# Will this change to a Trainium2 kernel pass its check?

The kernel runs 3 model parts in a row (dcn, ernie, nllbd) on the 8 cores of one Trainium2 chip. It is written with Tile and Bass and kept as a source tree under src/, which a build step joins into one file. The check builds it, runs it in the instruction-level simulator with the race detector on, and compares the outputs with a reference. The source before the change passes.

## The change

~~~diff
--- a/src/ernie/plan.py
+++ b/src/ernie/plan.py
@@ -8,9 +8,9 @@
             ("w_k", "dcn", "a_mlp", [128, 8, 128], BF),
             ("w_v", "dcn", "a_mlp", [128, 8, 128], BF),
             ("w_o", "a_qkv", "n_mlp", [128, 2, 1024], BF),
-            ("w_gate", "a_qkv", "b_mlp", [128, 8, 384], BF),
-            ("w_up", "a_qkv", "b_mlp", [128, 8, 384], BF),
-            ("w_down", "a_qkv", "b_down", [128, 3, 1024], BF),
+            ("w_gate", "a_qkv", "end", [128, 8, 384], BF),
+            ("w_up", "a_qkv", "end", [128, 8, 384], BF),
+            ("w_down", "a_qkv", "end", [128, 3, 1024], BF),
         ),
         (
             KEEP,
@@ -65,9 +65,9 @@
         ),
         (
             at(30),
-            ("y1A", "a_down", "b_o", [128, 8, 32], BF),
+            ("y1A", "a_down", "end", [128, 8, 32], BF),
             ("odd", "a_down", "a_down", [128, 8, 16], BF),
-            ("rows1A", "a_down", "b_o", [32, 1024], BF),
+            ("rows1A", "a_down", "end", [32, 1024], BF),
         ),
     )
 def wave_b():
--- a/src/ernie/project.py
+++ b/src/ernie/project.py
@@ -18,7 +18,7 @@
         squared.append(s.DVE.mark(nc.vector.tensor_tensor(half(sq, 0), half(y, 0), half(y, 0), MUL)))
         squared.append(s.ACT.mark(nc.scalar.activation(half(sq, 1), half(y, 1), F.Square)))
         t = sq[:, :, :].rearrange("p (q h) (c n) -> p q h c n", h=2, c=4)
-        warm(k, bank, 20 if w.name == "A" else 4)
+        warm(k, bank, 12 if w.name == "A" else 4)
         for kk in range(8):
             s.wait(k.pe, squared[kk // 4])
             mm = nc.tensor.matmul(shape(bank[:, :T], w), lhsT=k["mean1024"][:, :], rhs=t[:, :, kk // 4, kk % 4, :], start=kk == 0, stop=kk == 7)
--- a/src/schedule.py
+++ b/src/schedule.py
@@ -13,7 +13,7 @@
 from src.nllbd import plan as nllbd_plan
 from src.nllbd import weights as nllbd_weights
 from src.nllbd.config import V
-STAGES = "start dcn a_qkv a_attn a_e a_o a_mlp a_down n_self n_cross n_mlp b_o b_mlp b_down end".split()
+STAGES = "start dcn a_qkv a_attn a_e a_o a_mlp a_down n_self n_cross n_mlp end".split()
 TOTAL = 207 * 1024
 TABLES = "natural_log_exp_and_others"
 def open_kernel(tc, ins, outs):
@@ -104,7 +104,7 @@
     with exchange.gather(k, mixed, "a0") as send:
         attend.attend(k, "cross", k["n_ck"], values, 384, k.column["nllbd_b_cv"], (0, 1), False, lambda: beside("x1"))
         send(k["n_mix"][:, :])
-    beside("open_h h2 send_h fu rB1")
+    beside("open_h h2 send_h fu rB1 rB2")
     for _ in exchange.on_root(k):
         output.store_e(k, root0)
         k.sp.dma_start(k.outs[1][0:256, :].rearrange("(r t) f -> r t f", r=8), root1[:, :, :])
@@ -123,10 +123,9 @@
     with exchange.gather(k, root, "a0") as send:
         nllbd_mlp.finish(k, (0, 1))
         send(k["y2rows"][:, :])
-    beside("open_dx d0 d1 d2 send_dx open_dy d3 d4 send_dy rB2 rB3")
+    beside("open_dx d0 rB3 d1 d2 send_dx open_dy d3 d4 send_dy")
     nllbd_mlp.order(k)
     k.sp.dma_start(k.outs[2][:, :], k["y2out"][:, :])
-    k.at("b_o")
     k.at("end")
 def vectors(k):
     with k.section("turn v1", "side", ["ident"]) as s:
~~~

## Review

The diff drops the stages b_o, b_mlp and b_down and the k.at("b_o") mark, moves the piece rB2 earlier in src/schedule.py, and lengthens several lifetimes in src/ernie/plan.py. Starting from the diff's hunks in src/schedule.py: in which order do the stages, gathers and side pieces run there, and who calls k.at?

~~~text
$ cat -n src/schedule.py | sed -n '14,93p'
14	from src.nllbd import weights as nllbd_weights
15	from src.nllbd.config import V
16	STAGES = "start dcn a_qkv a_attn a_e a_o a_mlp a_down n_self n_cross n_mlp b_o b_mlp b_down end".split()
17	TOTAL = 207 * 1024
18	TABLES = "natural_log_exp_and_others"
19	def open_kernel(tc, ins, outs):
20	    constants, end = consts.plan(203 * 1024, 158 * 1024, "start", "end")
21	    tables = []
22	    for name, wide, rows_at, turned in (("v0", 4, 162, "dcn"), ("v1", 4, 140, "a_down"), ("v2", 1, 141, "a_down")):
23	        table, end = columns.plan(end, name, wide, rows_at * 1024, turned)
24	        tables.append(table)
25	    return Kernel(tc, ins, outs, Arena(tc, [dcn_plan.plan(), ernie_plan.plan(), nllbd_plan.plan(), constants, *tables], STAGES, TOTAL))
26	def stream_on(k, stream):
27	    stream.issue("ernie", weights.others(k), 2)
28	    stream.issue("nllbd", [nllbd_weights.loads(k, name) for name in ("n_qkv", "n_cq", "n_o", "n_co", "n_up", "n_down")], 1)
29	def between(k, stream, sums):
30	    k.at("a_qkv")
31	    weights.fold(k, ["w_k", "w_v"], "ernie_g_a")
32	    with exchange.gather(k, k["y_allB"][:, :, :], "b") as send:
33	        memory.turn(k, (6, 7))
34	        vectors(k)
35	        output.join_rest(k, sums)
36	        own_tokens(k, stream.rank, A)
37	        stream_on(k, stream)
38	        project.scales(k, A, k.bank(3))
39	        output.add_rest(k, (4, 5))
40	        send(flat(k["yB"]))
41	    project.wave_a(k, A)
42	    project.values(k, A, k.bank(0))
43	    k.at("a_attn")
44	    attend_a.weights(k, A)
45	    memory.project(k, (6, 7))
46	def ernie(k, stream, beside):
47	    with exchange.swap(k, k["partsA"][:, :, :], "a1") as send:
48	        attend_a.mix(k, A)
49	        share.all_of(k, A, "mix W_o A", "w_o", k["mixA"], (0, 1, 2, 3))
50	        send(heads(k["shareA"]))
51	    k.at("a_e")
52	    root0 = k.nc.dram_tensor("root0", [8, 64, 512], BF)
53	    with exchange.to_root(k, [root0[:, :, :]], "r0") as send:
54	        output.rows_of_e(k, k.bank(4))
55	        send([k["rowsE"][:, :]])
56	    k.at("a_o")
57	    beside("p0 scales p1 rA0")
58	    with exchange.gather(k, k["h2_allA"][:, :, :], "a0") as send:
59	        tokens.out_residual(k, A, k.bank(0))
60	        beside("p2")
61	        tokens.out_norm(k, A, k.bank(1))
62	        send(flat(k["h2A"]))
63	    k.at("a_mlp")
64	    beside("fg p3")
65	    with exchange.swap(k, k["partsA"][:, :, :], "a1") as send:
66	        for m in range(3):
67	            both = k.bank(m)
68	            mlp.products(k, A, m, both[:, :256], both[:, 256:])
69	            mlp.activate(k, A, m, both[:, :256], both[:, 256:])
70	        k.act.preload_act_table_set(TABLES)
71	        share.all_of(k, A, "hid W_down A", "w_down", k["hidA"], (3, 0, 1, 2))
72	        send(heads(k["shareA"]))
73	    k.at("a_down")
74	    beside("turns fq s0 s1 s2 rA1")
75	    with exchange.gather(k, k["x3_all"][:, :, :], "a0") as send:
76	        tokens.down_residual(k, A, k.bank(0))
77	        send(flat(k["odd"]))
78	    beside("s3 s4")
79	    root1 = k.nc.dram_tensor("root1A", [8, 32, 1024], BF)
80	    with exchange.to_root(k, [root1[:, :, :]], "r1a") as send:
81	        tokens.rows(k, A, k.bank(1))
82	        send([k["rows1A"][:, :]])
83	    beside("s5 s6 s7 rA2")
84	    return root0, root1
85	def nllbd(k, beside, root0, root1):
86	    mixed, b_v = k["n_mix_all"][:, :, :], k["n_bias"][:, V : V + 1]
87	    k.at("n_self")
88	    state.start(k)
89	    state.centred(k, "xn0", 0, gathered=True)
90	    beside("s8 s9")
91	    attend.own(k, (0, 1, 3))
92	    state.add_bias(k, "xn0", "nllbd_b_o")
93	    with exchange.gather(k, mixed, "a1") as send:
~~~

The diff shows the hunks at lines 104 and 123 of src/schedule.py only in part. Starting from these hunks: what runs between the two places where rB2 is named before and after the change, and where do k.at and the end stage stand relative to the last side pieces?

~~~text
$ cat -n src/schedule.py | sed -n '94,160p'
94	        attend.attend(k, "self", k["n_k"], [k["n_v"][:, :]], 96, b_v, (0, 1), True, lambda: beside("s10"))
95	        send(k["n_mix"][:, :])
96	    beside("open_ox o0 o1 o2 send_ox open_oy o3 o4 send_oy rA3")
97	    state.project(k, "xn0", "xn1", "n_o", (0, 1))
98	    state.centred(k, "xn1", 0)
99	    k.at("n_cross")
100	    beside("fc rB0")
101	    attend.cross_query(k, (3, 1))
102	    state.add_bias(k, "xn1", "nllbd_b_co")
103	    values = [k["n_cv"][:, i, :] for i in range(3)]
104	    with exchange.gather(k, mixed, "a0") as send:
105	        attend.attend(k, "cross", k["n_ck"], values, 384, k.column["nllbd_b_cv"], (0, 1), False, lambda: beside("x1"))
106	        send(k["n_mix"][:, :])
107	    beside("open_h h2 send_h fu rB1")
108	    for _ in exchange.on_root(k):
109	        output.store_e(k, root0)
110	        k.sp.dma_start(k.outs[1][0:256, :].rearrange("(r t) f -> r t f", r=8), root1[:, :, :])
111	    state.project(k, "xn1", "xn0", "n_co", (0, 1))
112	    k.at("n_mlp")
113	    state.centred(k, "xn0", 0)
114	    beside("g0")
115	    with exchange.swap(k, k["n_parts"][:, :, :], "a1") as send:
116	        nllbd_mlp.up(k, (0, 3, 1))
117	        state.add_bias(k, "xn0", "nllbd_b_down")
118	        beside("u0 g1 a0")
119	        nllbd_mlp.share(k, "xn0", (0, 1))
120	        send(k["n_part"][:, :, :])
121	    beside("u1 g2 a1 u2 a2")
122	    root = k["root2"][:, :, :]
123	    with exchange.gather(k, root, "a0") as send:
124	        nllbd_mlp.finish(k, (0, 1))
125	        send(k["y2rows"][:, :])
126	    beside("open_dx d0 d1 d2 send_dx open_dy d3 d4 send_dy rB2 rB3")
127	    nllbd_mlp.order(k)
128	    k.sp.dma_start(k.outs[2][:, :], k["y2out"][:, :])
129	    k.at("b_o")
130	    k.at("end")
131	def vectors(k):
132	    with k.section("turn v1", "side", ["ident"]) as s:
133	        s.wait(k.pe, columns.turn(k, s, "v1", k.bank(3)))
134	        columns.turn(k, s, "v2", k.bank(3))
135	    attend.clear(k)
136	def other_pieces(k):
137	    folds = {"fc": "n_cq", "fq": "n_qkv", "fu": "n_up"}
138	    pieces = {piece: lambda name=name: nllbd_weights.fold(k, name, k.bank(3)) for piece, name in folds.items()}
139	    pieces["fg"] = lambda: weights.fold(k, ["w_gate", "w_up"], "ernie_g_m")
140	    return pieces
141	def finish(k, beside):
142	    root = k["root1B"][:, :, :]
143	    with exchange.to_root(k, [root], "r1b", lambda dst, r: dst[r % 2 * 64 : r % 2 * 64 + 64, r // 2, :]) as send:
144	        beside("y1")
145	        send([k["rows1B"][:, :]])
146	    for _ in exchange.on_root(k):
147	        k.sp.dma_start(k.outs[1][256:768, :].rearrange("(r t) f -> t r f", t=128), root)
148	def run(tc, ins, outs):
149	    k = open_kernel(tc, ins, outs)
150	    with tc.manual_schedule():
151	        stream = Stream(k)
152	        k.act.preload_act_table_set(TABLES)
153	        with exchange.gather(k, k["y_allA"][:, :, :], "a0") as send:
154	            sums = layers.run(k, stream)
155	            send(flat(k["yA"]))
156	        between(k, stream, sums)
157	        pieces = wave_b.pieces(k, stream.rank) | other_pieces(k)
158	        def beside(names):
159	            for name in names.split():
160	                pieces.pop(name.replace("_", " "))()
~~~

The diff changes the last stage of w_gate, w_up, w_down, y1A and rows1A in src/ernie/plan.py. Starting from that file: which offsets do these tiles have, and which other tiles of wave_a and wave_b share their regions?

~~~text
$ cat -n src/ernie/plan.py | sed -n '1,80p'
1	from src.common.arena import BF, F32, KB, blocks
2	W, B_WORK, A_WORK, KEEP = 64 * KB, 94 * KB, 142 * KB, 175 * KB
3	def weights():
4	    return blocks(
5	        (
6	            W,
7	            ("w_q", "dcn", "a_mlp", [128, 8, 256], BF),
8	            ("w_k", "dcn", "a_mlp", [128, 8, 128], BF),
9	            ("w_v", "dcn", "a_mlp", [128, 8, 128], BF),
10	            ("w_o", "a_qkv", "n_mlp", [128, 2, 1024], BF),
11	            ("w_gate", "a_qkv", "b_mlp", [128, 8, 384], BF),
12	            ("w_up", "a_qkv", "b_mlp", [128, 8, 384], BF),
13	            ("w_down", "a_qkv", "b_down", [128, 3, 1024], BF),
14	        ),
15	        (
16	            KEEP,
17	            ("tab", "dcn", "a_o", [128, 2, 768], BF),
18	            ("y_allA", "start", "n_self", [128, 8, 256], BF),
19	            ("y_allB", "a_qkv", "end", [128, 8, 512], BF),
20	        ),
21	        (A_WORK, ("turn_rows", "start", "dcn", [128, 2, 6, 64], BF), ("turn_dup", "start", "dcn", [128, 2, 6, 64, 2], BF)),
22	        (198 * KB, *((f"rows0_{i}", "a_o", "end", [128, 1024], BF) for i in range(2))),
23	        (
24	            0,
25	            ("root1B", "end", "end", [128, 4, 1024], BF),
26	        ),
27	    )
28	def wave_a():
29	    at = lambda kb: A_WORK + int(kb * KB)
30	    return blocks(
31	        (
32	            at(0),
33	            ("kA", "a_qkv", "n_self", [128, 256], BF),
34	            ("vA", "a_qkv", "n_self", [128, 2, 128], BF),
35	            ("qA", "a_qkv", "a_attn", [128, 2, 256], BF),
36	            ("x0A", "a_qkv", "a_o", [128, 8, 32], BF),
37	            ("x1A", "a_o", "a_down", [128, 8, 32], F32),
38	            ("partsA", "a_attn", "a_down", [128, 8, 256], BF),
39	            ("h2_allA", "a_o", "a_mlp", [128, 8, 256], BF),
40	        ),
41	        (
42	            at(12),
43	            ("sq_yA", "a_qkv", "a_qkv", [128, 8, 256], BF),
44	            ("rstdA", "a_qkv", "a_qkv", [128, 256], F32),
45	            ("csA", "a_qkv", "a_qkv", [128, 2, 256], BF),
46	            ("rawA", "a_qkv", "a_qkv", [128, 3, 256], BF),
47	            ("vTA", "a_qkv", "a_qkv", [128, 256], BF),
48	            ("prodA", "a_qkv", "a_qkv", [128, 6, 256], BF),
49	        ),
50	        (
51	            at(12),
52	            ("pA", "a_attn", "a_attn", [128, 768], BF),
53	            ("pTA", "a_attn", "a_attn", [128, 768], BF),
54	            ("statA", "a_attn", "a_attn", [128, 2, 4], F32),
55	            ("mixA", "a_attn", "a_attn", [128, 2, 256], BF),
56	        ),
57	        (
58	            at(17),
59	            ("shareA", "a_attn", "a_mlp", [128, 8, 8, 32], BF),
60	            ("sqA", "a_o", "a_o", [128, 8, 32], BF),
61	            ("rA", "a_o", "a_o", [128, 32], F32),
62	            ("h2A", "a_o", "a_o", [128, 8, 32], BF),
63	            *((f"{n}A{i}", "a_mlp", "a_mlp", [128, 256], F32) for n in ("th", "g") for i in range(2)),
64	            ("hidA", "a_mlp", "a_mlp", [128, 3, 256], BF),
65	        ),
66	        (
67	            at(30),
68	            ("y1A", "a_down", "b_o", [128, 8, 32], BF),
69	            ("odd", "a_down", "a_down", [128, 8, 16], BF),
70	            ("rows1A", "a_down", "b_o", [32, 1024], BF),
71	        ),
72	    )
73	def wave_b():
74	    at = lambda kb: B_WORK + int(kb * KB)
75	    return blocks(
76	        (at(0), ("sq_yB", "a_o", "a_o", [128, 8, 512], BF)),
77	        (at(0), *((f"shareB{i}", "n_self", "n_mlp", [128, 8, 4, 64], BF) for i in range(2))),
78	        (
79	            at(8),
80	            ("rstdB", "a_o", "a_down", [128, 512], F32),
~~~

The diff removes the stage names b_o, b_mlp and b_down from STAGES and removes one k.at mark, but plan files elsewhere may still name them. Starting from those names: which lines of src/ still mention them, and which lines call at( or use STAGES, TOTAL, or the piece names rB1, rB2 and rB3?

~~~text
$ grep -rnE 'b_o"|b_mlp|b_down|STAGES|TOTAL|rB[0-9]|def at\(|k\.at\(|def beside|def warm' src
src/ernie/plan.py:11:            ("w_gate", "a_qkv", "b_mlp", [128, 8, 384], BF),
src/ernie/plan.py:12:            ("w_up", "a_qkv", "b_mlp", [128, 8, 384], BF),
src/ernie/plan.py:13:            ("w_down", "a_qkv", "b_down", [128, 3, 1024], BF),
src/ernie/plan.py:68:            ("y1A", "a_down", "b_o", [128, 8, 32], BF),
src/ernie/plan.py:70:            ("rows1A", "a_down", "b_o", [32, 1024], BF),
src/nllbd/config.py:5:SHARED = ["nllbd_" + n for n in ("g_a", "b_a", "b_o", "g_c", "b_c", "b_co", "g_m", "b_m", "b_down")]
src/schedule.py:16:STAGES = "start dcn a_qkv a_attn a_e a_o a_mlp a_down n_self n_cross n_mlp b_o b_mlp b_down end".split()
src/schedule.py:17:TOTAL = 207 * 1024
src/schedule.py:25:    return Kernel(tc, ins, outs, Arena(tc, [dcn_plan.plan(), ernie_plan.plan(), nllbd_plan.plan(), constants, *tables], STAGES, TOTAL))
src/schedule.py:30:    k.at("a_qkv")
src/schedule.py:43:    k.at("a_attn")
src/schedule.py:51:    k.at("a_e")
src/schedule.py:56:    k.at("a_o")
src/schedule.py:63:    k.at("a_mlp")
src/schedule.py:73:    k.at("a_down")
src/schedule.py:87:    k.at("n_self")
src/schedule.py:92:    state.add_bias(k, "xn0", "nllbd_b_o")
src/schedule.py:99:    k.at("n_cross")
src/schedule.py:100:    beside("fc rB0")
src/schedule.py:107:    beside("open_h h2 send_h fu rB1")
src/schedule.py:112:    k.at("n_mlp")
src/schedule.py:117:        state.add_bias(k, "xn0", "nllbd_b_down")
src/schedule.py:126:    beside("open_dx d0 d1 d2 send_dx open_dy d3 d4 send_dy rB2 rB3")
src/schedule.py:129:    k.at("b_o")
src/schedule.py:130:    k.at("end")
src/schedule.py:158:        def beside(names):
src/dcn/layers.py:67:    k.at("dcn")
src/common/warm.py:1:def warm(k, bank, n, wide=4):
src/common/arena.py:19:    def at(self, stage):
src/common/kernel.py:15:    def at(self, stage):
~~~

The grep shows the removed stages named in STAGES, in k.at("b_o") and in five lines of src/ernie/plan.py, which the diff replaces; dcn, nllbd and the tables do not name them. Open hazards: a tile lifetime to end that overlaps root1B or others, rB2 opened between n_cross gather and root1 store, and bank sharing. From k.at and TOTAL: how does src/common/arena.py place and free tiles?

~~~text
$ cat -n src/common/arena.py | sed -n '1,75p'
1	from math import prod
2	from concourse import mybir
3	BF, F32 = mybir.dt.bfloat16, mybir.dt.float32
4	KB = 1024
5	SIZE = {BF: 2, F32: 4}
6	class Arena:
7	    def __init__(self, tc, plans, stages, total):
8	        self.nc, self.stage = tc.nc, {s: i for i, s in enumerate(stages)}
9	        self.base = -(-self.nc.sbuf_base // 32) * 32
10	        self.guard = self.nc.sbuf_tensor("arena", [128, total], mybir.dt.uint8)
11	        self.guard.__enter__()
12	        self.plan, self.placed, self.total = {}, {}, total
13	        for plan in plans:
14	            for name, entry in plan.items():
15	                assert name not in self.plan, name
16	                self.plan[name] = entry
17	        self.check()
18	        self.banks, self.now = {}, 0
19	    def at(self, stage):
20	        assert self.stage[stage] >= self.now, stage
21	        self.now = self.stage[stage]
22	    def span(self, name):
23	        first, last, offset, shape, dtype = self.plan[name]
24	        return self.stage[first], self.stage[last], offset, offset + prod(shape[1:]) * SIZE[dtype]
25	    def check(self):
26	        spans = sorted(((self.span(n), n) for n in self.plan), key=lambda x: x[0][2])
27	        for i, ((a0, a1, lo, hi), name) in enumerate(spans):
28	            assert lo % 32 == 0 and hi <= self.total, (name, lo, hi)
29	            for (b0, b1, low, _), other in spans[i + 1 :]:
30	                if low >= hi:
31	                    break
32	                assert a1 < b0 or b1 < a0, f"{name} and {other} share bytes from {low} in stages {max(a0, b0)}..{min(a1, b1)}"
33	    def __getitem__(self, name):
34	        first, last = self.span(name)[:2]
35	        assert first <= self.now <= last, f"{name} is used in stage {list(self.stage)[self.now]}"
36	        if name not in self.placed:
37	            _, _, offset, shape, dtype = self.plan[name]
38	            self.placed[name] = self.nc.alloc_sbuf_tensor_at(name, shape, dtype, offset=self.base + offset)
39	        return self.placed[name]
40	    def pair(self, i):
41	        if not self.banks:
42	            for name in (0, 1, 2, 3, 4, 6):
43	                self.banks[name] = self.nc.alloc_psum_tensor(f"bank{name}", [128, 512 if name < 4 else 1024], F32)
44	        return self.banks[i][:, :]
45	    def bank(self, i):
46	        at = 512 * (i % 2)
47	        return self.pair(i) if i < 4 else self.pair(i - i % 2)[:, at : at + 512]
48	    def close(self):
49	        self.guard.__exit__(None, None, None)
50	def follow(offset, *entries):
51	    plan = {}
52	    for name, first, last, shape, dtype in entries:
53	        plan[name] = (first, last, offset, shape, dtype)
54	        offset += -(-prod(shape[1:]) * SIZE[dtype] // 32) * 32
55	    return plan, offset
56	def blocks(*all_blocks):
57	    plan = {}
58	    for offset, *entries in all_blocks:
59	        plan |= follow(offset, *entries)[0]
60	    return plan
~~~

Arena.check in src/common/arena.py lines 25-32 refuses any two tiles whose bytes and stage spans both overlap, and __getitem__ checks the stage at use; so lengthened spans can be refused. From wave_b in src/ernie/plan.py, named at line 73: which tiles of wave_b lie at 76 to 94 KB or 172 to 175 KB, and until which stage do they live?

~~~text
$ cat -n src/ernie/plan.py | sed -n '73,140p'
73	def wave_b():
74	    at = lambda kb: B_WORK + int(kb * KB)
75	    return blocks(
76	        (at(0), ("sq_yB", "a_o", "a_o", [128, 8, 512], BF)),
77	        (at(0), *((f"shareB{i}", "n_self", "n_mlp", [128, 8, 4, 64], BF) for i in range(2))),
78	        (
79	            at(8),
80	            ("rstdB", "a_o", "a_down", [128, 512], F32),
81	            ("csB", "a_o", "a_down", [128, 2, 512], BF),
82	            *((f"rawB{i}", "a_o", "a_down", [128, 512], BF) for i in range(3)),
83	            ("prodB", "a_o", "a_down", [128, 2, 512], BF),
84	        ),
85	        (at(8), *((f"partsB{i}", "n_self", "end", [128, 8, 256], BF) for i in range(2))),
86	        (
87	            at(21),
88	            ("qB", "a_qkv", "n_self", [128, 2, 512], BF),
89	            ("kB", "a_qkv", "n_self", [128, 512], BF),
90	            ("vTB", "a_o", "a_down", [128, 512], BF),
91	            ("vB", "a_qkv", "n_self", [128, 4, 128], BF),
92	            ("x0B", "a_o", "n_cross", [128, 8, 64], BF),
93	            *((name, "a_mlp", "n_self", [128, 768], BF) for name in ("pB0", "pB1", "pB2", "pTB0", "pTB1")),
94	            *((f"statB{i}", "a_mlp", "n_self", [128, 2], F32) for i in range(3)),
95	            ("mixB", "a_mlp", "n_self", [128, 2, 512], BF),
96	        ),
97	        (
98	            at(36),
99	            ("h2_allB", "n_cross", "n_mlp", [128, 8, 512], BF),
100	            ("x1B", "n_cross", "end", [128, 8, 64], F32),
101	            ("sqB", "n_cross", "n_cross", [128, 8, 64], BF),
102	            ("rB", "n_cross", "n_cross", [128, 64], F32),
103	        ),
104	        (
105	            at(21),
106	            ("h2B", "n_cross", "n_cross", [128, 8, 64], BF),
107	        ),
108	        (at(27), *((f"{n}B{i}", "n_mlp", "n_mlp", [128, 512], F32) for n in ("th", "g") for i in range(2))),
109	        (at(22), ("hidB", "n_cross", "n_mlp", [128, 3, 512], BF)),
110	        (at(16), ("y1B", "end", "end", [128, 8, 64], BF), ("rows1B", "end", "end", [64, 1024], BF)),
111	    )
112	def plan():
113	    return weights() | wave_a() | wave_b()
~~~

Of wave_b, the tiles that begin in end are y1B and rows1B at 94+16 = 110 KB; with root1B at 0 KB they stay below or above 76-94 KB and 172 KB, so ernie_plan opens no overlap among tiles. From nllbd_plan in line 25 of src/schedule.py: which tiles of src/nllbd/plan.py live in end, and at which offsets?

~~~text
$ cat -n src/nllbd/plan.py | sed -n '1,75p'
1	from src.common.arena import BF, F32, KB, blocks
2	STATE = [128, 8, 96]
3	def plan():
4	    return blocks(
5	        (
6	            0,
7	            ("n_cq", "a_qkv", "n_cross", [128, 1, 8, 128], BF),
8	            ("n_qkv", "a_qkv", "n_self", [128, 3, 8, 128], BF),
9	            ("n_o", "a_qkv", "n_self", [128, 8, 1024], BF),
10	            ("n_co", "a_qkv", "n_cross", [128, 8, 1024], BF),
11	            ("n_up", "a_qkv", "n_mlp", [128, 8, 512], BF),
12	            ("n_down", "a_qkv", "n_mlp", [128, 4, 1024], BF),
13	        ),
14	        (
15	            190 * KB,
16	            ("mem_rows", "dcn", "a_qkv", [128, 3, 1024], BF),
17	        ),
18	        (165 * KB, ("n_kv", "dcn", "a_attn", [128, 2, 8, 128], BF)),
19	        (169 * KB, ("memT", "a_qkv", "a_attn", [128, 8, 384], BF)),
20	        (
21	            196 * KB,
22	            ("n_ck", "a_qkv", "n_cross", [128, 384], BF),
23	            ("n_cv", "a_qkv", "n_cross", [128, 3, 128], BF),
24	            ("n_bias", "a_down", "n_mlp", [128, 8], F32),
25	            ("n_q", "a_qkv", "n_cross", [128, 2, 96], BF),
26	        ),
27	        (
28	            155 * KB,
29	            ("xn0", "n_self", "n_mlp", STATE, F32),
30	            ("xn1", "n_self", "n_mlp", STATE, F32),
31	            ("n_cent", "n_self", "n_mlp", STATE, BF),
32	            ("n_t", "n_self", "n_mlp", [128, 4, 96], F32),
33	            ("n_vT", "n_self", "n_self", [128, 96], BF),
34	            ("n_xb", "n_self", "n_mlp", STATE, BF),
35	            ("n_sq", "n_self", "n_mlp", STATE, BF),
36	        ),
37	        (
38	            60 * KB,
39	            ("x3_all", "a_down", "n_mlp", [128, 8, 128], BF),
40	            ("n_mix_all", "a_down", "n_cross", [128, 8, 96], BF),
41	        ),
42	        (
43	            167 * KB + 512,
44	            ("n_p", "n_self", "n_cross", [96, 2, 384], BF),
45	            ("n_pT", "n_self", "n_cross", [128, 6, 96], BF),
46	            ("n_k", "n_self", "n_self", [128, 96], BF),
47	            ("n_v", "n_self", "n_self", [96, 128], BF),
48	            ("n_stat", "n_self", "n_cross", [96, 4], F32),
49	            ("n_mix", "n_self", "n_cross", [128, 96], BF),
50	            ("n_r", "n_self", "n_mlp", [128, 96], F32),
51	        ),
52	        (
53	            144 * KB,
54	            ("n_parts", "n_mlp", "n_mlp", STATE, BF),
55	            ("n_hid", "n_mlp", "n_mlp", [128, 4, 96], BF),
56	            ("n_part", "n_mlp", "n_mlp", STATE, BF),
57	            ("y2T", "n_mlp", "n_mlp", [128, 96], BF),
58	            ("y2rows", "n_mlp", "n_mlp", [96, 128], BF),
59	            ("root2", "n_mlp", "end", [96, 8, 128], BF),
60	            ("y2out", "n_mlp", "end", [96, 1024], BF),
61	        ),
62	    )
~~~

In src/nllbd/plan.py the tiles that last into end are root2 and y2out at 144 KB and above, all begun in n_mlp, so none newly meets 76-94 KB or 172 KB. Open now: rB2 in stage n_cross, where banks and rows may be shared. From pieces in wave_b: where are the pieces, their r steps and the rows0_ tiles defined and used?

~~~text
$ grep -rnE 'rows0_|"rA|"rB|f"r\{|pieces\[|def (pieces|store_e|rows_of_e|warm|order|finish|on_root|to_root|store|dcn_rows|emit|plan)\(|rest\(|warm\(' src
src/ernie/tokens.py:9:    warm(k, bank, 3)
src/ernie/mlp.py:15:            warm(k, k.bank(0), 4)
src/ernie/project.py:21:        warm(k, bank, 20 if w.name == "A" else 4)
src/ernie/project.py:113:            warm(k, bank, 4)
src/ernie/wave_b.py:51:        pieces[f"g{m}"] = lambda m=m: mlp.products(k, B, m, banks(m)[0], None)
src/ernie/wave_b.py:52:        pieces[f"u{m}"] = lambda m=m: mlp.products(k, B, m, None, banks(m)[1])
src/ernie/wave_b.py:53:        pieces[f"a{m}"] = lambda m=m: mlp.activate(k, B, m, *banks(m))
src/ernie/wave_b.py:57:    return {f"r{wave.name}{pair}": one(wave, pair) for wave in (A, B) for pair in range(4)}
src/ernie/wave_b.py:61:def pieces(k, rank):
src/ernie/plan.py:22:        (198 * KB, *((f"rows0_{i}", "a_o", "end", [128, 1024], BF) for i in range(2))),
src/ernie/plan.py:61:            ("rA", "a_o", "a_o", [128, 32], F32),
src/ernie/plan.py:102:            ("rB", "n_cross", "n_cross", [128, 64], F32),
src/ernie/plan.py:112:def plan():
src/ernie/attend_b.py:35:                warm(k, k.bank(2)[:, at : at + 128], 8, 1)
src/nllbd/mlp.py:13:        warm(k, k.bank(banks[2]), 5)
src/nllbd/mlp.py:54:def finish(k, banks):
src/nllbd/mlp.py:69:def order(k):
src/nllbd/plan.py:3:def plan():
src/nllbd/attend.py:32:        warm(k, second, 5)
src/nllbd/attend.py:58:        warm(k, k.bank(banks[1]), 5)
src/nllbd/attend.py:93:        warm(k, k.bank(banks[0]), 3)
src/schedule.py:35:        output.join_rest(k, sums)
src/schedule.py:39:        output.add_rest(k, (4, 5))
src/schedule.py:139:    pieces["fg"] = lambda: weights.fold(k, ["w_gate", "w_up"], "ernie_g_m")
src/schedule.py:141:def finish(k, beside):
src/dcn/output.py:13:def join_rest(k, arrived):
src/dcn/output.py:16:def add_rest(k, banks):
src/dcn/output.py:25:def rows_of_e(k, bank):
src/dcn/output.py:36:def store_e(k, root):
src/dcn/output.py:41:    nc, y, rows, n = k.nc, k["y_all" + wave.name], k[f"rows0_{slot}"], wave.pair
src/dcn/plan.py:4:def plan():
src/common/warm.py:1:def warm(k, bank, n, wide=4):
src/common/consts.py:12:def plan(offset, raw, first, last):
src/common/columns.py:2:def plan(offset, table, wide, rows_at, turned):
src/common/exchange.py:46:def to_root(k, dsts, stream, slot=lambda dst, r: dst[r]):
src/common/exchange.py:57:def on_root(k):
~~~

The grep shows the r pieces made by one(wave, pair) at src/ernie/wave_b.py:57, and rows0_{slot} used at src/dcn/output.py:41 with y_all of the wave. From that line: what does the row-writing function read, which engines and banks does it take, and what guards the reuse of slot 0 and 1?

~~~text
$ cat -n src/dcn/output.py | sed -n '10,60p'
10	        mark = s.DVE.mark(k.nc.vector.scalar_tensor_tensor(k[name][:, c, :], source, k["bias_sum"][:, c : c + 1], k["tmp"][:, c, ts], ADD, ADD))
11	    s.done(mark, k[name])
12	    return mark
13	def join_rest(k, arrived):
14	    with k.section("y0 rest", reads=["eps5", "v0_cols"]) as s:
15	        s.done(norm.join(k, s, "R", [*arrived, norm.gain(k, s, "R")]), *(k[n] for n in ("tmp", "half_g", "xf0", "xf1", "rstd0", "statR_own", "statR_oth")))
16	def add_rest(k, banks):
17	    with k.section("y0 B and E") as s:
18	        for name in ("yB", "yE"):
19	            mark = added(k, s, name, banks)
20	        s.done(mark, k["tmp"], k["bias_sum"], *(k.bank(b) for b in banks))
21	def in_order(t):
22	    return t.rearrange("t (h c p) -> t h p c", c=4, p=128)
23	def by_feature(t):
24	    return t.rearrange("t (h p c) -> t h p c", p=128, c=4)
25	def rows_of_e(k, bank):
26	    nc, y = k.nc, k["yE"]
27	    with k.section("rows E", reads=["ident"]) as s:
28	        out = bank.bitcast(BF)
29	        for c in range(4):
30	            t = nc.tensor.transpose(out[:64, c * 128 : c * 128 + 128], y[:, c, :], k["ident"][:, :])
31	        turned = s.PE.mark(t)
32	        s.wait(k.act, turned)
33	        copied = s.ACT.mark(nc.scalar.copy(by_feature(k["rowsE"][:, :]), in_order(out[:64, :512])))
34	        s.done(turned, y)
35	        s.done(copied, bank, k["rowsE"])
36	def store_e(k, root):
37	    for half in range(2):
38	        rows = k.outs[0][0:256, 512 * half : 512 * half + 512]
39	        k.sp.dma_start(rows.rearrange("(q t) f -> q t f", q=4), root[half::2, :, :])
40	def rows_of(k, wave, pair, bank, slot, chain):
41	    nc, y, rows, n = k.nc, k["y_all" + wave.name], k[f"rows0_{slot}"], wave.pair
42	    with k.section(f"rows {wave.name}{pair}", chain, ["ident"]) as s:
43	        out = bank.bitcast(BF)
44	        for h in range(2):
45	            for c in range(4):
46	                at = (4 * h + c) * 128
47	                t = nc.tensor.transpose(out[:n, at : at + 128], y[:, 2 * pair + h, c * n : c * n + n], k["ident"][:, :])
48	        turned = s.PE.mark(t)
49	        s.wait(k.act, turned)
50	        copied = s.ACT.mark(nc.scalar.copy(by_feature(rows[:n, :]), in_order(out[:n, :])))
51	        s.done(turned, y)
52	        s.done(copied, bank, rows)
53	    first = 256 + wave.first + n * pair
54	    k.act.dma_start(k.outs[0][first : first + n, :], rows[:n, :])
~~~

rows_of transposes eight blocks into bank, lets ACT copy them to rows0_{slot} at line 50 and stores by a DMA on the ACT queue at line 54, so slot order matters when rB2 moves ahead. From the one(wave, pair) line at src/ernie/wave_b.py:57: which bank and slot does rB2 get, and is either chosen by run order rather than by name?

~~~text
$ cat -n src/ernie/wave_b.py | sed -n '1,79p'
1	from src.common import exchange
2	from src.common.views import flat, heads, own_tokens
3	from src.dcn import output
4	from src.ernie import attend_b, mlp, project, share, tokens
5	from src.ernie.config import A, B
6	def projections(k, rank):
7	    def scales():
8	        own_tokens(k, rank, B)
9	        project.scales(k, B, k.bank(3))
10	    def chunk(c):
11	        if c < 4:
12	            project.chunk_product(k, B, c, k.bank(4 + c))
13	        if 0 < c < 4:
14	            project.chunk_swap(k, B, c - 1, k.bank(3 + c))
15	        if c > 1:
16	            project.chunk_turn(k, B, c - 2, k.bank(2 + c))
17	    def last():
18	        project.chunk_turn(k, B, 3, k.bank(7))
19	        chunk(4)
20	        project.values(k, B, k.bank(3))
21	    return {"scales": scales, "turns": last} | {f"p{c}": lambda c=c: chunk(c) for c in range(4)}
22	def attention(k):
23	    return {f"s{n}": lambda n=n: attend_b.piece(k, B, n) for n in range(attend_b.PIECES)}
24	def opening(kind, k, dst, src, prefix):
25	    held = {}
26	    def enter():
27	        held["context"] = kind(k, k[dst][:, :, :], "b")
28	        held["send"] = held["context"].__enter__()
29	    def leave():
30	        held["send"](src())
31	        held["context"].__exit__(None, None, None)
32	    return {f"open {prefix}": enter, f"send {prefix}": leave}
33	def shared(k, prefix, name, weight, act):
34	    banks = lambda i: (4, 5) if i % 2 == 0 else (6, 7)
35	    def product(i):
36	        if i < 4:
37	            share.products(k, B, name, weight, k[act], (2 * i, 2 * i + 1), banks(i))
38	        if i:
39	            share.evacuate(k, B, (2 * i - 2, 2 * i - 1), banks(i - 1))
40	    pieces = {f"{prefix}{i}": lambda i=i: product(i) for i in range(5)}
41	    for half, label in enumerate("xy"):
42	        pieces |= opening(exchange.swap, k, f"partsB{half}", lambda half=half: heads(k[f"shareB{half}"]), prefix + label)
43	    return pieces
44	def residual(k):
45	    pieces = {"x1": lambda: tokens.out_residual(k, B, k.bank(2)), "h2": lambda: tokens.out_norm(k, B, k.bank(2))}
46	    return pieces | opening(exchange.gather, k, "h2_allB", lambda: flat(k["h2B"]), "h")
47	def feed_forward(k):
48	    banks = lambda m: (k.bank(4), k.bank(5)) if m % 2 == 0 else (k.bank(6), k.bank(7))
49	    pieces = {}
50	    for m in range(3):
51	        pieces[f"g{m}"] = lambda m=m: mlp.products(k, B, m, banks(m)[0], None)
52	        pieces[f"u{m}"] = lambda m=m: mlp.products(k, B, m, None, banks(m)[1])
53	        pieces[f"a{m}"] = lambda m=m: mlp.activate(k, B, m, *banks(m))
54	    return pieces
55	def rows_of_y0(k):
56	    one = lambda wave, pair: lambda: output.rows_of(k, wave, pair, k.bank(3), pair % 2, "side")
57	    return {f"r{wave.name}{pair}": one(wave, pair) for wave in (A, B) for pair in range(4)}
58	def last(k):
59	    tokens.down_residual(k, B, k.bank(2))
60	    tokens.rows(k, B, k.bank(2))
61	def pieces(k, rank):
62	    out = projections(k, rank) | attention(k) | shared(k, "o", "mix W_o B", "w_o", "mixB") | residual(k)
63	    return out | rows_of_y0(k) | feed_forward(k) | shared(k, "d", "hid W_down B", "w_down", "hidB") | {"y1": lambda: last(k)}
~~~

Lines 55-57 fix bank 3 and slot pair % 2 by name: rB2 takes slot 0 after rB0, rB3 slot 1 after rB1, all in chain "side". Open: whether reuse of rows0_0 waits for the DMA of rB0, and what "side" orders. From k.section and k.at, grepped to src/common/kernel.py:15: what do section and at do with a chain and a stage?

~~~text
$ cat -n src/common/kernel.py | sed -n '1,80p'
1	from src.common.order import ENGINES, Line, Section
2	class Kernel:
3	    def __init__(self, tc, ins, outs, arena):
4	        self.tc, self.nc, self.ins, self.outs, self.arena = tc, tc.nc, ins, outs, arena
5	        nc = tc.nc
6	        self.pe, self.act, self.dve, self.pool, self.sp = nc.tensor, nc.scalar, nc.vector, nc.gpsimd, nc.sync
7	        self.every_line, self.line_sets, self.column, self.column_bf, self.rows = [], {}, {}, {}, {}
8	    def line(self, name):
9	        self.every_line.append(Line(self.tc, name))
10	        return self.every_line[-1]
11	    def section(self, name, chain="main", reads=()):
12	        if chain not in self.line_sets:
13	            self.line_sets[chain] = {e: self.line(f"{chain}_{e}") for e in ENGINES}
14	        return Section(self, name, self.line_sets[chain], reads)
15	    def at(self, stage):
16	        self.arena.at(stage)
17	    def bank(self, i):
18	        return self.arena.bank(i)
19	    def __getitem__(self, name):
20	        return self.arena[name]
~~~

src/common/kernel.py shows that a chain is one Line per engine and that at moves the stage; it did not show how wait, done or a DMA order accesses. The diff puts rB3 inside the opened swap dx. Which lines of src/common state the waits, releases, critical regions, semaphores and queues of Section and of the exchanges?

~~~text
$ grep -rnE 'critical|yield|then_inc|wait_|semaphore|dma_start|\.release|acquire|trigger|prepare|remote|def (done|wait|mark|__enter__|__exit__|swap|gather|warm)|touch|depend|(PE|matmul)\(' src/common
src/common/norm.py:6:        mm = k.nc.tensor.matmul(out, lhsT=k[matrix][:, :], rhs=act(c), start=c == 0, stop=c == chunks - 1)
src/common/warm.py:1:def warm(k, bank, n, wide=4):
src/common/warm.py:5:        k.nc.tensor.matmul(out, lhsT=ident[:, :], rhs=ident[:, :].unsqueeze(1).broadcast_to([128, wide, 128]), start=True, stop=True)
src/common/stream.py:19:                mark = self.inflight[line.name] = line.mark(self.k.sp.dma_start(dst, src), 16)
src/common/order.py:4:        self.name, self.sem, self.count = name, tc.alloc_semaphore(name), 0
src/common/order.py:5:    def mark(self, inst, by=1):
src/common/order.py:6:        inst.then_inc(self.sem, by)
src/common/order.py:15:    def __enter__(self):
src/common/order.py:17:        self.critical = self.k.tc.tile_critical(name=self.name, done=self.listed)
src/common/order.py:18:        self.critical.__enter__()
src/common/order.py:20:    def wait(self, engine, mark):
src/common/order.py:24:            engine.wait_ge(line.sem, value)
src/common/order.py:25:    def done(self, mark, *tensors):
src/common/order.py:29:    def __exit__(self, *failure):
src/common/order.py:34:        return self.critical.__exit__(*failure)
src/common/columns.py:14:        mark = line.mark(queue.dma_start(rows[at : at + n, :], k.ins[name].rearrange("(k p) -> k p", p=width)), 16)
src/common/pairs.py:18:                    pool.wait_ge(line.sem, value)
src/common/pairs.py:19:                pool.remote_dma(dst, src, remote_sem=arrived, local_sem=self.sent.sem, **to)
src/common/pairs.py:20:        pool.wait_ge(self.sent.sem, ENGINES * len(self.queue))
src/common/exchange.py:30:        yield lambda src: send(cc, dst, src)
src/common/exchange.py:36:            cc.remote_dma(dst, src, remote_sem=arrived, **to)
src/common/exchange.py:37:        cc.wait_inc(arrived, engines, acquire=[dst])
src/common/exchange.py:41:    cc.wait_inc(arrived, cc.remote_dma_broadcast_einops(dst, src, remote_sem=arrived, **pattern), acquire=[dst])
src/common/exchange.py:42:def gather(k, dst, stream):
src/common/exchange.py:44:def swap(k, dst, stream):
src/common/exchange.py:52:                cc.remote_dma(slot(dst, rank_of(arm)), src, remote_sem=arrived, **to)
src/common/exchange.py:55:                cc.wait_inc(arrived, total, acquire=dsts)
src/common/exchange.py:60:            yield arm
src/common/views.py:9:    k.sp.dma_start(out, y[:, bass.ds(rank // 2, 1), :, :, bass.ds(rank % 2 * w.own, w.own)])
~~~

The grep showed marks as then_inc on the Line of an engine, waits as wait_ge, done as the list handed to tile_critical, and exchanges that wait on remote arrivals. It did not show the bodies of wait and done or what an open exchange holds. Which outcome does the check give for the changed kernel?

## Verdict

1. The change drops three stages, lengthens five tile lifetimes to end, moves rB2 after rB1 and rB3 between d0 and d1, and cuts warm from 20 to 12.
2. Arena.check (arena.py:25-32) refuses tiles that share bytes and stages. The grep finds the removed stages in ernie/plan.py lines that the diff replaces, and in STAGES and k.at. New partners of the longer lives must begin in end: root1B at 0 KB, y1B and rows1B from 110 KB; nllbd/plan.py has none. The weights stay in 76-94 KB, y1A and rows1A in 172-175 KB. The plans of dcn, constants and tables were not opened; a tile beginning in end there is unlikely.
3. rB2 now runs in n_cross. y_allB (a_qkv to end) and rows0_0 (a_o to end) are live, so arena.py:35 holds.
4. Bank 3 and slot pair % 2 are fixed by name (wave_b.py:56). rows_of lists bank and rows in done (output.py:51-52), and tile_critical receives that list. The wait of rB2's copy for rB0's DMA likely comes from Tile's tracking; that code was not read, so this stays open and weighs most.
5. rB3 inside the open swap dx adds a DMA on the ACT queue (output.py:54). Other sections run inside open exchanges; a block is unlikely, but the body of exchange was not read.
6. warm issues matmuls with start and stop both true (warm.py:5), so fewer likely change no value. The likely outcome is a pass.

Forecast: passes.

## The check

~~~text
tile_stack_dcn_ernie_nllbd.py: 42 modules, 1995 lines
Relative error of output 0 in the simulator: 2.633e-03
Relative error of output 1 in the simulator: 4.375e-03
Relative error of output 2 in the simulator: 5.528e-03
1 passed
~~~

## What the pass rests on

The check passed, with relative errors of 2.633e-03, 4.375e-03 and 5.528e-03. The wait of rB2's copy for rB0's DMA on rows0_0 was left open there, since the code of Tile's tracking was not read and src/common/order.py was seen only in fragments. From the done line 25 of that file: what do wait, done and __exit__ do with listed tensors, and what becomes of a tensor left out?

~~~text
$ cat -n src/common/order.py | sed -n '1,45p'
1	ENGINES = ("pe", "act", "dve", "pool", "sp")
2	class Line:
3	    def __init__(self, tc, name):
4	        self.name, self.sem, self.count = name, tc.alloc_semaphore(name), 0
5	    def mark(self, inst, by=1):
6	        inst.then_inc(self.sem, by)
7	        self.count += by
8	        return self, self.count
9	class Section:
10	    def __init__(self, k, name, lines, reads):
11	        self.k, self.name, self.lines, self.reads = k, name, lines, reads
12	        self.listed, self.waited = {}, {}
13	        for engine in ENGINES:
14	            setattr(self, engine.upper(), lines[engine])
15	    def __enter__(self):
16	        assert not any(line.count for line in self.k.every_line), "sections do not nest"
17	        self.critical = self.k.tc.tile_critical(name=self.name, done=self.listed)
18	        self.critical.__enter__()
19	        return self
20	    def wait(self, engine, mark):
21	        line, value = mark
22	        if self.waited.get((id(engine), line.name), 0) < value:
23	            self.waited[id(engine), line.name] = value
24	            engine.wait_ge(line.sem, value)
25	    def done(self, mark, *tensors):
26	        line, value = mark
27	        whole = [getattr(t, "tensor", t).ap() for t in tensors]
28	        self.listed.setdefault((line.sem, value), []).extend(whole)
29	    def __exit__(self, *failure):
30	        for line in self.k.every_line:
31	            if line.count:
32	                self.listed.setdefault((line.sem, line.count), []).extend((self.k[t] if isinstance(t, str) else t).ap() for t in self.reads)
33	                line.count = 0
34	        return self.critical.__exit__(*failure)
~~~

order.py lines 25-34 collect, per semaphore count, the tensors that tile_critical receives, append the reads at every used line and set the counts back to zero; a tensor left out of done is not shown to be freed by any count. From line 17: where does lib/concourse define tile_critical and state what done means for a listed and an unlisted tensor?

~~~text
$ grep -rnE 'def tile_critical|done=|done:|done\b.*(sem|list|tensor|tile)|not listed|unlisted' lib/concourse/tile.py
(nothing)
~~~

Nothing in lib/concourse/tile.py matched those patterns, so what done means for listed and unlisted tensors is still open. From line 17 of src/common/order.py, the call of tile_critical: in which files of lib/concourse does that name occur, and on which lines does its definition or docstring stand?

~~~text
$ grep -rnE tile_critical lib/concourse
(library or docs, not printed)
~~~

The grep points to lib/concourse/tile_rust.pyi line 849 for the definition of tile_critical. It did not show what done means. From that line: what does its docstring say of tensors under done, of tensors in no entry, and of semaphores that two sections share?

~~~text
$ cat -n lib/concourse/tile_rust.pyi | sed -n '849,925p'
(library or docs, not printed)
~~~

Of tile_critical those lines give the signature alone, in which done is a map from a semaphore and count to access patterns; they did not say what happens to a tensor in no entry or to shared semaphores. From that parameter name and tile_critical: does a page under docs/ say which instructions wait for a listed count, and what holds for tensors left out?

~~~text
$ grep -rnE 'done=|`done`|done\[|\bdone\b.*(critical|section|count|semaphore)' docs
(library or docs, not printed)
~~~

The page docs/trainium-docs/programming-models/02-tile.md says that a listed tile counts as finished when the counts of all keys that list it are reached, and that the drains stay where done= omits a tensor which the context writes or which alloc_sbuf_tensor_at placed; leaving the bank out may thus fail nowhere. If rows_of frees bank 3 at the PE mark in place of the ACT mark, what does the check report?

In src/dcn/output.py line 52, rows_of frees the bank at copied, the mark of the ACT copy that reads it. The change puts rB1 and rB2 next to each other, both on bank 3, so this count is what should hold rB2's transposes on PE until rB1's copy has read the bank. With the bank listed under turned, the mark of the last transpose, PE likely overwrites bank 3 while ACT still reads it. The rows tile stays under copied, so its DMA keeps its wait.

~~~diff
--- a/src/dcn/output.py
+++ b/src/dcn/output.py
@@ -49,7 +49,8 @@
         s.wait(k.act, turned)
         copied = s.ACT.mark(nc.scalar.copy(by_feature(rows[:n, :]), in_order(out[:n, :])))
         s.done(turned, y)
-        s.done(copied, bank, rows)
+        s.done(turned, bank)
+        s.done(copied, rows)
     first = 256 + wave.first + n * pair
     k.act.dma_start(k.outs[0][first : first + n, :], rows[:n, :])
 
~~~

Data race: the build likely succeeds, and the race detector should report a RaceCondition in PSUM bank 3 between the ACT copy of one rows section and a later PE write, likely rB2's transposes after rB1.

~~~text
tile_stack_dcn_ernie_nllbd.py: 42 modules, 1996 lines
E   concourse.bass_interp.WorkerRaceCondition: Worker process crashed during simulation: 2 (exit code 1), 3 (exit code 1), 4 (exit code 1), 5 (exit code 1), 8 (exit code 1)
E   Worker 2 raised bass_rust.PsumBankConflict: PSUM bank conflict (core 1): PE WRITE(bank3) and the earlier Activation READ(bank3) both use PSUM bank 3, partitions 0-31, and nothing orders them: the earlier instruction is Activation instruction #87 and engine PE is only synchronized with Activation instructions through #85. Two engines may not access one 2048-byte PSUM bank within the same 32-partition quadrant at the same time, reads included and whether or not their bytes overlap (here partitions 0-63 on Activation and 0-127 on PE): the bank is one single-ported RAM per partition and the hardware does not arbitrate. On trn2 the NEFF runs to completion and NRT reports TRAINIUM_NC_ERROR_TYPE_PSUM_COLLISION (NRT_EXEC_COMPLETED_WITH_ERR, code 1004), a colliding read can return corrupted data and a colliding Activation or DVE write is mostly dropped; measured for every pairing of a PE write, an Activation read or write and a DVE read or write in one block, clean across quadrants and across banks. Order the two with a semaphore wait, or put them on different banks. (neuron-cc's schedule
E   Prior Instruction I-4143 : ACT TensorCopy wait:S[DMAHOSTGEN3_88]>=32 out=[dt.bfloat16@timed_kernel/rows0_1_4131_set:[[1024, 64], [1, 1024]]] in=[dt.bfloat16@bank3_set:[[1024, 64], [512, 2], [1, 128], [128, 4]]]  update:S[side_act]++1 layer=timed_kernel
E   Current Instruction I-4192 :  PE Matmult wait:S[side_dve]>=65 out=[dt.bfloat16@bank3_set:[[1024, 128], [1, 128]]] in=[dt.bfloat16@timed_kernel/ident_215_set:[[128, 128], [1, 128]], dt.bfloat16@timed_kernel/pB1_4087_set:[[768, 128], [1, 128]]] start_tensor_calc=True stop_tensor_calc=True is_transpose=True tile_size=(128, 128) tile_position=(0, 0)  layer=timed_kernel
E   Prior READ AP: PhysicalAccessPattern(ap=[[1024, 64], [512, 2], [1, 128], [128, 4]], offset=0, dtype=dt.bfloat16, dynamic_ap_info=None, memref='bank3', memsetref='bank3_set', shape_register=None, bass_ap=None)
E   Current WRITE AP: PhysicalAccessPattern(ap=[[1024, 128], [1, 128]], offset=0, dtype=dt.bfloat16, dynamic_ap_info=None, memref='bank3', memsetref='bank3_set', shape_register=None, bass_ap=None)
E   Prior Instruction Traceback:
E     File "test_sim_stack_dcn_ernie_nllbd.py", line 1161, in test_tile_stack_dcn_ernie_nllbd
E       _rtest()
E     File "test_sim_stack_dcn_ernie_nllbd.py", line 867, in test_tile_stack_dcn_ernie_nllbd
E       _ret = tile_stack_dcn_ernie_nllbd_kernel(tc, ins, outs)
E     File "src/main.py:9, in tile_stack_dcn_ernie_nllbd_kernel
E       schedule__run(tc, ins, outs)
E     File "src/schedule.py:160, in schedule__run
E       schedule__nllbd(k, beside, *schedule__ernie(k, stream, beside))
E     File "src/schedule.py:74, in schedule__ernie
E       beside("turns fq s0 s1 s2 rA1")
E     File "src/schedule.py:159, in beside
E       pieces.pop(name.replace("_", " "))()
E     File "src/ernie/wave_b.py:56, in <lambda>
E       one = lambda wave, pair: lambda: dcn_output__rows_of(k, wave, pair, k.bank(3), pair % 2, "side")
E     File "src/dcn/output.py:50, in dcn_output__rows_of
E       copied = s.ACT.mark(nc.scalar.copy(dcn_output__by_feature(rows[:n, :]), dcn_output__in_order(out[:n, :])))
E   Current Instruction Traceback:
E     File "test_sim_stack_dcn_ernie_nllbd.py", line 1161, in test_tile_stack_dcn_ernie_nllbd
E       _rtest()
E     File "test_sim_stack_dcn_ernie_nllbd.py", line 867, in test_tile_stack_dcn_ernie_nllbd
E       _ret = tile_stack_dcn_ernie_nllbd_kernel(tc, ins, outs)
E     File "src/main.py:9, in tile_stack_dcn_ernie_nllbd_kernel
E       schedule__run(tc, ins, outs)
E     File "src/schedule.py:160, in schedule__run
E       schedule__nllbd(k, beside, *schedule__ernie(k, stream, beside))
E     File "src/schedule.py:78, in schedule__ernie
E       beside("s3 s4")
E     File "src/schedule.py:159, in beside
E       pieces.pop(name.replace("_", " "))()
E     File "src/ernie/wave_b.py:23, in <lambda>
E       return {f"s{n}": lambda n=n: ernie_attend_b__piece(k, ernie_config__B, n) for n in range(ernie_attend_b__PIECES)}
E     File "src/ernie/attend_b.py:44, in ernie_attend_b__piece
E       t = nc.tensor.transpose(turned[:, j * 128 : j * 128 + 128], p[:, j * 128 : j * 128 + 128], k["ident"][:, :])
E   (The other workers' errors are in this exception's `raised`, and on stderr.)
1 failed
~~~

## Why

The changed kernel passed. In rows_of (src/dcn/output.py:52) bank 3, which the pieces rA0 to rB3 all use (src/ernie/wave_b.py:56), is listed at copied, the mark of the ACT copy that reads it. The break listed it at turned, the PE mark, and failed: worker 2 raised PsumBankConflict, with nothing ordering rA1's ACT copy from bank 3 before a PE transpose into it (src/ernie/attend_b.py:44, from "s3 s4"). That pair stands ahead of the moved rB2 and rB3 in src/schedule.py; the runs isolate neither these moves nor the longer lifetimes nor the shorter warm.

To carry away: in these runs, with bank 3 listed by rows_of at the ACT copy's mark the kernel passed, and with it listed at the earlier PE mark a later PE write conflicted with that copy.

Read before the verdict: src/schedule.py:14-93, src/schedule.py:94-160, src/ernie/plan.py:1-80, src/common/arena.py:1-75, src/ernie/plan.py:73-140, src/nllbd/plan.py:1-75, src/dcn/output.py:10-60, src/ernie/wave_b.py:1-79, src/common/kernel.py:1-80.
